# Will this change to a Trainium2 kernel pass its check?

The kernel runs 3 model parts in a row (jina, sd15, granite350) on the 8 cores of one Trainium2 chip. It is written with Tile and Bass and kept as a source tree under src/, which a build step joins into one file. The check builds it, runs it in the instruction-level simulator with the race detector on, and compares the outputs with a reference. The source before the change passes.

## The change

~~~diff
--- a/src/common/stream.py
+++ b/src/common/stream.py
@@ -1,3 +1,7 @@
+def blocks(tensor, dst, src, width=256):
+    n = dst.shape[-1]
+    cut = lambda ap, a: ap[:, a : min(n, a + width)] if len(ap.shape) == 2 else ap[:, :, a : min(n, a + width)]
+    return [(tensor, cut(dst, a), cut(src, a)) for a in range(0, n, width)]
 class Stream:
     def __init__(self, k):
         self.k = k
--- a/src/granite/load.py
+++ b/src/granite/load.py
@@ -1,3 +1,4 @@
+from src.common.stream import blocks
 from src.granite.config import PAIRS
 TILED = "(t p) c -> p t c"
 STEP = PAIRS // 4
@@ -13,5 +14,5 @@
 def weights(k, names, after):
     t = k.granite
     tensors = {"q": t.wq, "k": t.wk, "v": t.wv, "o": t.wo, "gate": t.w_gate, "up": t.w_up, "down": t.w_down}
-    k.stream.load("g_load_w", [_weight(k, tensors[x], x) for x in names], after=after)
+    k.stream.load("g_load_w", [load for x in names for load in blocks(*_weight(k, tensors[x], x))], after=after)
 
--- a/src/jina/attend.py
+++ b/src/jina/attend.py
@@ -50,20 +50,15 @@
         s.dve(k.dve.tensor_scalar(out=diag[:], in0=k.const.eye[:], scalar1=t.inv[b][:], scalar2=None, op0=ALU.mult))
 def turn(k, u):
     t, b, b4, b5, pt, diag = k.jina, u.b, k.ps.b4, k.ps.b5, k.jina.pt[u.d], k.jina.diag[u.d]
-    with Section(k, "j_turn", pt, b4) as s:
+    with Section(k, "j_turn", pt) as s:
         at = lambda j: slice(128 * j, 128 * j + 128)
-        for j in range(4):
-            last = mm.turn(k, b4[:, at(j)], t.p[b][:, at(j)], diag[:])
-        n = s.pe(last)
-        k.act.wait_ge(s.PE, n)
-        s.act(k.act.copy(out=pt[:, 0:512], in_=b4[:]))
-        for j in range(2):
-            last = mm.turn(k, b5[:, at(j)], t.p[b][:, at(4 + j)], diag[:])
-        s.out(s.PE, s.pe(last), t.p[b], diag, b5)
-def leave(k, u):
-    pt, b5 = k.jina.pt[u.d], k.ps.b5
-    with Section(k, "j_leave", pt, b5) as s:
-        s.dve(k.dve.tensor_copy(out=pt[:, 512:768], in_=b5[:, 0:256]))
+        for bank, first, count in ((b4, 0, 4), (b5, 4, 2)):
+            for j in range(count):
+                last = mm.turn(k, bank[:, at(j)], t.p[b][:, at(first + j)], diag[:])
+            n = s.pe(last)
+            k.act.wait_ge(s.PE, n)
+            s.out(s.ACT, s.act(k.act.copy(out=pt[:, 128 * first : 128 * (first + count)], in_=bank[:, 0 : 128 * count])), bank)
+        s.out(s.PE, n, t.p[b], diag)
 def mix(k, u):
     t, p, pt, half = k.jina, u.p, k.jina.pt[u.d], u.p.part.half
     bank = k.ps.b6 if u.c == 2 else k.ps.b7
@@ -77,11 +72,7 @@
         blocks = 128 // half
         dst = p.mix[:, blocks * u.i : blocks * (u.i + 1), :]
         split = lambda ap: ap.rearrange("p (s i) -> p s i", i=half)
-        if u.c == 1:
-            k.act.wait_ge(s.PE, n)
-            s.act(k.act.activation(out=dst[:, :, 0:half], in_=split(bank[:, 0:128]), func=ACT.Identity, bias=vectors.column(k, "jina_b_v", 0, 128)))
-        else:
-            k.dve.wait_ge(s.PE, n)
-            bias = vectors.column(k, "jina_b_v", 1, 64)
-            s.dve(k.dve.tensor_scalar(out=dst[0:64, :, half : 2 * half], in0=split(out), scalar1=bias, scalar2=None, op0=ALU.add))
+        k.act.wait_ge(s.PE, n)
+        part, src, rows = (dst[:, :, 0:half], bank[:, 0:128], 128) if u.c == 1 else (dst[0:64, :, half : 2 * half], out, 64)
+        s.act(k.act.activation(out=part, in_=split(src), func=ACT.Identity, bias=vectors.column(k, "jina_b_v", u.c - 1, rows)))
 
--- a/src/jina/load.py
+++ b/src/jina/load.py
@@ -1,4 +1,5 @@
 from concourse import bass
+from src.common.stream import blocks
 TILED = "(t p) c -> p t c"
 def _weight(k, w, x):
     return w, w[:], k.ins[f"jina_w_{x}"][:, :].rearrange(TILED, p=128)
@@ -22,7 +23,8 @@
             loads.append((t.xo, t.xo[at : at + p.half, :], rows[bass.ds(k.pid, 1), parity][0]))
             at += p.half
     wo = ins["jina_w_o"][:, :].rearrange("(g r) f -> r g f", r=192)
-    loads += [(t.wo_ab, t.wo_ab[:], wo[0:128]), (t.wo_c, t.wo_c[0:64], wo[128:192])]
-    loads += [_weight(k, w, x) for w, x in ((t.w_gate, "gate"), (t.w_up, "up"), (t.w_down, "down"))]
+    loads += blocks(t.wo_ab, t.wo_ab[:], wo[0:128]) + blocks(t.wo_c, t.wo_c[0:64], wo[128:192])
+    for w, x in ((t.w_gate, "gate"), (t.w_up, "up"), (t.w_down, "down")):
+        loads += blocks(*_weight(k, w, x))
     k.stream.load("j_load_own", loads)
 
--- a/src/jina/qkv.py
+++ b/src/jina/qkv.py
@@ -24,9 +24,13 @@
         for f in range(6):
             last = mm.turn(k, bank[:, 128 * f : 128 * f + 128], t.x[i][:, 128 * f : 128 * f + 128], k.const.eye[:])
         n = s.pe(last)
-        k.dve.wait_ge(s.PE, n)
-        src = bank[:, 0:768].rearrange("p (f r) -> p f r", f=6)
-        free.append((s.DVE, s.dve(k.dve.tensor_copy(out=t.x_t[:, :, 128 * i : 128 * i + 128], in_=src))))
+        dst, src = t.x_t[:, :, 128 * i : 128 * i + 128], bank[:, 0:768].rearrange("p (f r) -> p f r", f=6)
+        if i % 2:
+            k.act.wait_ge(s.PE, n)
+            free.append((s.ACT, s.act(k.act.copy(out=dst, in_=src))))
+        else:
+            k.dve.wait_ge(s.PE, n)
+            free.append((s.DVE, s.dve(k.dve.tensor_copy(out=dst, in_=src))))
 def _features(k, ps, w, lo, hi, n):
     t = k.jina
     for a in range(0, n, 512):
--- a/src/schedule.py
+++ b/src/schedule.py
@@ -88,8 +88,6 @@
             j_attend.scores(k, u[n + 1], pair[(n + 1) % 2])
         if n < 9:
             j_attend.weigh(k, u[n], pair[n % 2])
-        if n >= 2:
-            j_attend.leave(k, u[n - 2])
         if 1 <= n < 10:
             j_attend.invert(k, u[n - 1])
             j_attend.turn(k, u[n - 1])
@@ -109,8 +107,8 @@
     exchange.scatter(k, rest.mix_in[:], rest.mix[:], "side")
     ffn.table(k, ffn.TANH)
     j_mixer.add_bias(k, crit)
-    s_memory.make(k)
-    warm(k, ps.P0, 5)
+    _keys(k, 6, (ps.P0, 0), (ps.b4, 0), (ps.b5, 0))
+    warm(k, ps.P0, 3)
     there = token.new(k)
     banks = (ps.b7[:], 0), (ps.P1[:, 0:512], 0), (ps.P1[:, 512:1024], 1)
     ffn.whole(k, j_mixer.net(k, crit), (ps.P1, ps.b6, ps.b7), banks, there)
@@ -118,9 +116,8 @@
     g_load.past_keys(k, 1, None)
     ffn.table(k, ffn.LOGS)
     exchange.scatter(k, crit.sums[:], crit.all[:])
+    s_memory.make(k)
     exchange.gather(k, k.sd15.cross[:], k.sd15.pack[:], "side")
-    j_mixer.project(k, rest)
-    norm.center(k, j_mixer.job(k, rest, "a"))
     vectors.make(k, 1, ps.b4)
     j_mixer.total(k, crit)
     g_load.weights(k, "q", token.drop(k))
@@ -132,14 +129,13 @@
     drip = lambda n: lambda: _drip(k, n)
     _norm(k, s_own.first_job(k, crit.y_t), lambda: warm(k, ps.P1, 3, 512), lambda: None)
     exchange.gather(k, every, t.h[:].rearrange(FLAT))
-    norm.finish(k, j_mixer.job(k, rest, "a"))
+    j_mixer.project(k, rest)
+    norm.layer(k, j_mixer.job(k, rest, "a"))
     exchange.gather(k, rest.all[:], rest.x1_b[:].rearrange(FLAT), "side")
     s_own.residual(k, crit.y_t)
-    rows_out.turn(k, crit.y_t, crit.y, 6, 32, ps.P0)
-    turn(3)()
     s_own.scores(k)
     g_load.weights(k, "kv", token.drop(k))
-    turn(3)()
+    turn(4)()
     s_own.values(k)
     exchange.scatter(k, sums, every)
     k.drip = ffn.drip(k, j_mixer.net(k, rest))
@@ -148,7 +144,7 @@
     ffn.table(k, ffn.LOGS)
     s_cross.total(k)
     g_load.weights(k, "o", token.drop(k))
-    _norm(k, s_cross.job(k, "c"), drip(3), lambda: None)
+    norm.layer(k, s_cross.job(k, "c"))
     s_cross.add_bias(k, "sd15_b_co")
     s_cross.scores(k)
     ffn.table(k, ffn.TANH)
@@ -157,18 +153,19 @@
     ffn.table(k, ffn.LOGS)
     s_cross.project(k)
     g_keys.rotation(k)
-    _norm(k, s_cross.job(k, "m"), drip(3), lambda: None)
+    norm.layer(k, s_cross.job(k, "m"))
+    rows_out.turn(k, crit.y_t, crit.y, 6, 32, ps.P0)
     exchange.gather(k, every, t.h[:].rearrange(FLAT))
     rows_out.send(k, "j_crit", crit.y, 32, 768, k.outs[0][0:256, :])
     ffn.table(k, ffn.TANH)
     s_cross.add_bias(k, "sd15_b_down")
     j_mixer.add_bias(k, rest)
-    drip(9)()
+    drip(12)()
     there = token.new(k)
     ffn.whole(k, s_feed.net(k), (ps.P1, ps.b6, ps.b7), ((ps.b7[:], 0), (ps.P1[:, 0:512], 0), (ps.P1[:, 512:1024], 1)), there)
     g_load.past_values(k, 0, 3, there)
     exchange.scatter(k, sums, every)
-    drip(9)()
+    drip(12)()
     ffn.table(k, ffn.LOGS)
     s_feed.total(k)
     g_load.past_values(k, 3, 4, token.drop(k))
@@ -177,16 +174,16 @@
     t, ps, rest, crit = k.granite, k.ps, k.jina.rest, k.jina.crit
     every, sums = t.all[:, :, 0:128], t.sums[:, :, 0:128]
     g_project.start(k, k.sd15.y_t)
-    _keys(k, 4, (ps.P0, 0), (ps.b7, 0))
+    _keys(k, 2, (ps.P0, 0), (ps.b7, 0))
     norm.rms(k, g_project.job(k, "a"))
     _keys(k, 2, (ps.P0, 0), (ps.b7, 0))
     g_project.project(k)
-    _keys(k, 4, (ps.P0, 0), (ps.b7, 0))
-    _drip(k, 4)
+    _keys(k, 2, (ps.P0, 0), (ps.b7, 0))
+    _drip(k, 3)
     g_attend.scores(k)
-    _drip(k, 5)
+    _drip(k, 6)
     g_attend.weights(k)
-    _drip(k, 60)
+    _drip(k, 9)
     exchange.scatter(k, rest.sums[:], rest.all[:], "side")
     g_attend.values(k)
     rows_out.turn(k, k.sd15.y_t, k.sd15.y, 5, 32, ps.P0)
--- a/src/sd15/load.py
+++ b/src/sd15/load.py
@@ -1,3 +1,4 @@
+from src.common.stream import blocks
 TILED = "(t p) c -> p t c"
 def memory(k):
     t, ins = k.sd15, k.ins
@@ -12,11 +13,11 @@
 def cross(k, after):
     t, (_, _, cq) = k.sd15, _weight(k, k.sd15.wcq, "cq")
     co = k.ins["sd15_w_co"][:, :].rearrange("(h e) c -> e h c", h=8)
-    k.stream.load("s_load_cross", [(t.wcq, t.wcq[:, :, 0:640], cq), (t.wco, t.wco[:], co)], after=after)
+    k.stream.load("s_load_cross", blocks(t.wcq, t.wcq[:, :, 0:640], cq) + blocks(t.wco, t.wco[:], co), after=after)
 def feed(k, after):
     t, down = k.sd15, k.ins["sd15_w_down"]
-    k.stream.load("s_load_feed", [
-        _weight(k, t.w_gate, "gate"), _weight(k, t.w_up, "up"),
-        (t.w_down, t.w_down[:, 0:2, :], down[0:256, :].rearrange(TILED, p=128)), (t.w_down, t.w_down[0:64, 2, :], down[256:320, :]),
-    ], after=after)
+    loads = [*blocks(*_weight(k, t.w_gate, "gate")), *blocks(*_weight(k, t.w_up, "up"))]
+    loads += blocks(t.w_down, t.w_down[:, 0:2, :], down[0:256, :].rearrange(TILED, p=128))
+    loads += blocks(t.w_down, t.w_down[0:64, 2, :], down[256:320, :])
+    k.stream.load("s_load_feed", loads, after=after)
 
~~~

## Review

The diff moves s_memory.make, j_mixer.project, rows_out.turn and several _keys calls inside src/schedule.py, and puts banks b4 and b5 into a new _keys call. Starting from those hunks: what order do the calls around them have before the change, and how does _keys use its banks?

~~~text
$ cat -n src/schedule.py | sed -n '28,107p'
28	    k.jina = j_plan.place(k.arena)
29	    k.sd15 = s_plan.place(k.arena, k.jina)
30	    k.granite = g_plan.place(k.arena, k.jina)
31	    k.vec_rows = vectors.table(jina.VECTORS, sd15.VECTORS + granite.VECTORS)
32	    with tc.manual_schedule():
33	        _begin(k)
34	        _jina(k)
35	        _sd15(k)
36	        _granite(k)
37	def _norm(k, job, gap, rest):
38	    norm.center(k, job)
39	    gap()
40	    norm.finish(k, job)
41	    rest()
42	def _begin(k):
43	    name = lambda layer: [n for n, _ in layer]
44	    t, ps = k.jina, k.ps
45	    j_load.keys(k)
46	    consts.make(k)
47	    k.dve.memset(k.sd15.wcq[:, :, 640:688], 0.0)
48	    k.dve.memset(t.wo_c[64:128], 0.0)
49	    for p in (t.crit, t.rest):
50	        k.dve.memset(p.mix[:], 0.0)
51	    k.pid = k.sp.partition_id()
52	    k.parity = k.sp.snap(k.pid & 1)
53	    j_load.positions(k)
54	    consts.load_own(k)
55	    j_load.others(k)
56	    vectors.load(k, name(jina.VECTORS)[:3], "act")
57	    ffn.table(k, ffn.LOGS)
58	    warm(k, ps.b7, 10)
59	    vectors.load(k, name(jina.VECTORS)[3:], "sp")
60	    j_qkv.turn(k)
61	    j_qkv.keys(k)
62	    consts.spread_own(k, ps.b6)
63	    j_attend.gaps(k)
64	    vectors.make(k, 0, ps.b7)
65	    j_load.own(k)
66	    s_load.memory(k)
67	    s_load.own(k, None)
68	    vectors.load(k, name(sd15.VECTORS + granite.VECTORS), "sp")
69	    g_keys.shift_table(k)
70	    s_load.cross(k, None)
71	    j_qkv.project(k)
72	    j_attend.biases(k)
73	    j_mixer.own_rows(k)
74	    g_load.past_keys(k, 0, None)
75	def _keys(k, n, *banks):
76	    for i in range(n):
77	        k.keys.send(banks[i % len(banks)])
78	def _drip(k, n):
79	    for _ in range(n):
80	        next(k.drip, None)
81	def _attention(k):
82	    crit, rest = k.jina.crit, k.jina.rest
83	    u = j_attend.units(crit, 0) + j_attend.units(rest, 3)
84	    pair = (k.ps.P0, k.ps.P1)
85	    j_attend.scores(k, u[0], pair[0])
86	    for n in range(11):
87	        if n < 8:
88	            j_attend.scores(k, u[n + 1], pair[(n + 1) % 2])
89	        if n < 9:
90	            j_attend.weigh(k, u[n], pair[n % 2])
91	        if n >= 2:
92	            j_attend.leave(k, u[n - 2])
93	        if 1 <= n < 10:
94	            j_attend.invert(k, u[n - 1])
95	            j_attend.turn(k, u[n - 1])
96	        if n >= 2:
97	            j_attend.mix(k, u[n - 2])
98	        if n == 4:
99	            exchange.scatter(k, crit.mix_in[:], crit.mix[:])
100	def _jina(k):
101	    t, ps = k.jina, k.ps
102	    crit, rest = t.crit, t.rest
103	    k.keys = g_keys.drip(k)
104	    next(k.keys)
105	    _attention(k)
106	    j_mixer.project(k, crit)
107	    _norm(k, j_mixer.job(k, crit, "a"), lambda: warm(k, ps.P1, 3, 512), lambda: warm(k, ps.P1, 2, 512))
~~~

These lines show k.keys as a generator fed by send, and the crit projection at line 106, after the hunk that removes leave and before the hunk that moves s_memory.make; the body of warm was not shown. From the same hunks: in which order do the remaining _keys, _drip, s_memory.make, weights and exchange calls stand?

~~~text
$ cat -n src/schedule.py | sed -n '107,186p'
107	    _norm(k, j_mixer.job(k, crit, "a"), lambda: warm(k, ps.P1, 3, 512), lambda: warm(k, ps.P1, 2, 512))
108	    exchange.gather(k, crit.all[:], crit.x1_b[:].rearrange(FLAT))
109	    exchange.scatter(k, rest.mix_in[:], rest.mix[:], "side")
110	    ffn.table(k, ffn.TANH)
111	    j_mixer.add_bias(k, crit)
112	    s_memory.make(k)
113	    warm(k, ps.P0, 5)
114	    there = token.new(k)
115	    banks = (ps.b7[:], 0), (ps.P1[:, 0:512], 0), (ps.P1[:, 512:1024], 1)
116	    ffn.whole(k, j_mixer.net(k, crit), (ps.P1, ps.b6, ps.b7), banks, there)
117	    s_load.feed(k, there)
118	    g_load.past_keys(k, 1, None)
119	    ffn.table(k, ffn.LOGS)
120	    exchange.scatter(k, crit.sums[:], crit.all[:])
121	    exchange.gather(k, k.sd15.cross[:], k.sd15.pack[:], "side")
122	    j_mixer.project(k, rest)
123	    norm.center(k, j_mixer.job(k, rest, "a"))
124	    vectors.make(k, 1, ps.b4)
125	    j_mixer.total(k, crit)
126	    g_load.weights(k, "q", token.drop(k))
127	    _norm(k, j_mixer.job(k, crit, "m"), lambda: warm(k, ps.P1, 3, 512), lambda: None)
128	def _sd15(k):
129	    t, ps, rest, crit = k.sd15, k.ps, k.jina.rest, k.jina.crit
130	    every, sums = t.all[:, :, 0:160], t.sums[:, :, 0:160]
131	    turn = lambda n: lambda: _keys(k, n, (ps.P0, 0), (ps.b4, 0), (ps.b5, 0))
132	    drip = lambda n: lambda: _drip(k, n)
133	    _norm(k, s_own.first_job(k, crit.y_t), lambda: warm(k, ps.P1, 3, 512), lambda: None)
134	    exchange.gather(k, every, t.h[:].rearrange(FLAT))
135	    norm.finish(k, j_mixer.job(k, rest, "a"))
136	    exchange.gather(k, rest.all[:], rest.x1_b[:].rearrange(FLAT), "side")
137	    s_own.residual(k, crit.y_t)
138	    rows_out.turn(k, crit.y_t, crit.y, 6, 32, ps.P0)
139	    turn(3)()
140	    s_own.scores(k)
141	    g_load.weights(k, "kv", token.drop(k))
142	    turn(3)()
143	    s_own.values(k)
144	    exchange.scatter(k, sums, every)
145	    k.drip = ffn.drip(k, j_mixer.net(k, rest))
146	    ffn.table(k, ffn.TANH)
147	    drip(9)()
148	    ffn.table(k, ffn.LOGS)
149	    s_cross.total(k)
150	    g_load.weights(k, "o", token.drop(k))
151	    _norm(k, s_cross.job(k, "c"), drip(3), lambda: None)
152	    s_cross.add_bias(k, "sd15_b_co")
153	    s_cross.scores(k)
154	    ffn.table(k, ffn.TANH)
155	    drip(3)()
156	    s_cross.values(k)
157	    ffn.table(k, ffn.LOGS)
158	    s_cross.project(k)
159	    g_keys.rotation(k)
160	    _norm(k, s_cross.job(k, "m"), drip(3), lambda: None)
161	    exchange.gather(k, every, t.h[:].rearrange(FLAT))
162	    rows_out.send(k, "j_crit", crit.y, 32, 768, k.outs[0][0:256, :])
163	    ffn.table(k, ffn.TANH)
164	    s_cross.add_bias(k, "sd15_b_down")
165	    j_mixer.add_bias(k, rest)
166	    drip(9)()
167	    there = token.new(k)
168	    ffn.whole(k, s_feed.net(k), (ps.P1, ps.b6, ps.b7), ((ps.b7[:], 0), (ps.P1[:, 0:512], 0), (ps.P1[:, 512:1024], 1)), there)
169	    g_load.past_values(k, 0, 3, there)
170	    exchange.scatter(k, sums, every)
171	    drip(9)()
172	    ffn.table(k, ffn.LOGS)
173	    s_feed.total(k)
174	    g_load.past_values(k, 3, 4, token.drop(k))
175	    g_load.weights(k, ("gate", "up", "down"), None)
176	def _granite(k):
177	    t, ps, rest, crit = k.granite, k.ps, k.jina.rest, k.jina.crit
178	    every, sums = t.all[:, :, 0:128], t.sums[:, :, 0:128]
179	    g_project.start(k, k.sd15.y_t)
180	    _keys(k, 4, (ps.P0, 0), (ps.b7, 0))
181	    norm.rms(k, g_project.job(k, "a"))
182	    _keys(k, 2, (ps.P0, 0), (ps.b7, 0))
183	    g_project.project(k)
184	    _keys(k, 4, (ps.P0, 0), (ps.b7, 0))
185	    _drip(k, 4)
186	    g_attend.scores(k)
~~~

The lines show 3+3+4+2+4 = 16 key sends, and s_memory.make before s_load.feed, g_load.past_keys and crit.sums scatter at 112-120; the change places it after them. The diff's call s_memory.make leads here: which tiles does it read and write, on which engines and banks?

~~~text
$ cat -n src/sd15/memory.py | sed -n '1,60p'
1	from src.common import mm
2	from src.common.section import Section
3	from src.sd15.config import MEM, WIDTH
4	def make(k):
5	    t, eye, wide, b4 = k.sd15, k.const.eye, k.ps.P0, k.ps.b4
6	    with Section(k, "s_memory", t.mem, t.mem_t, t.wck, t.wcv, t.pack, eye, wide, b4) as s:
7	        z = s.dve(k.dve.memset(t.pack[:], 0.0))
8	        for f in range(6):
9	            last = mm.turn(k, wide[:, 128 * f : 128 * f + 128], t.mem[:, 128 * f : 128 * f + 128], eye[:])
10	        n = s.pe(last)
11	        k.dve.wait_ge(s.PE, n)
12	        d = s.dve(k.dve.tensor_copy(out=t.mem_t[:], in_=wide[:, 0:768].rearrange("p (f r) -> p f r", f=6)))
13	        k.pe.wait_ge(s.DVE, d)
14	        keys, values = b4[0:WIDTH, 0:MEM], b4[:, MEM : MEM + WIDTH]
15	        mm.acc(k, keys, ((t.wck[:, f, :], t.mem_t[:, f, :]) for f in range(6)))
16	        n = s.pe(mm.acc(k, values, ((t.mem_t[:, f, :], t.wcv[:, f, :]) for f in range(6))))
17	        k.dve.wait_ge(s.PE, n)
18	        k.dve.wait_ge(s.DVE, z)
19	        s.dve(k.dve.tensor_copy(out=t.pack[0:WIDTH, 0:MEM], in_=keys))
20	        s.dve(k.dve.tensor_copy(out=t.pack[:, MEM : MEM + WIDTH], in_=values))
~~~

The call k.sd15 = s_plan.place at schedule.py:29 shows where the tiles of the moved s_memory.make are placed; the previous lines did not show offsets. Where does src/sd15/plan.py place its sources, its results and the feed weights of s_load.feed?

~~~text
$ cat -n src/sd15/plan.py | sed -n '1,60p'
1	from types import SimpleNamespace
2	from src.common.arena import F32
3	from src.sd15.config import D, HEADS, KEYS, MEM, ROWS, TILES, WIDTH
4	def place(arena, jina):
5	    t = SimpleNamespace(all=jina.crit.all, sums=jina.crit.sums, big=jina.crit.big, hid=jina.crit.hid, y=jina.y_s)
6	    w = arena.region("sd15_weights")
7	    t.wcq = w.place("s_wcq", [128, TILES, D + 48])
8	    t.wco = w.place("s_wco", [WIDTH, HEADS, D])
9	    t.wq, t.wk, t.wv = (w.place(f"s_w{x}", [128, TILES, WIDTH]) for x in "qkv")
10	    t.wo = w.place("s_wo", [WIDTH, D])
11	    t.w_gate, t.w_up = (w.place(f"s_w_{x}", [128, TILES, 320]) for x in ("gate", "up"))
12	    t.w_down = w.place("s_w_down", [128, 3, D])
13	    m = arena.region("sd15_memory")
14	    t.mem, t.mem_t = m.place("s_mem", [128, 768]), m.place("s_mem_t", [128, 6, 128])
15	    t.wck, t.wcv = (m.place(f"s_wc{x}", [128, 6, WIDTH]) for x in "kv")
16	    t.pack = m.place("s_pack", [128, MEM + WIDTH])
17	    t.cross = arena.consts.place("s_cross", [128, 8, MEM + WIDTH])
18	    _rows(t, arena.region("sd15_rows"))
19	    _attention(t, arena.region("jina_rows", jina.crit.scratch))
20	    return t
21	def _attention(t, r):
22	    t.qk, t.v_t = r.place("s_qk", [WIDTH, 2 * KEYS]), r.place("s_v_t", [WIDTH, KEYS])
23	    t.v = r.place("s_v", [128, 2, WIDTH])
24	    t.p, t.pt = r.place("s_p", [128, 2, KEYS]), r.place("s_pt", [128, 2, KEYS])
25	    t.mix = r.place("s_mix", [WIDTH, KEYS])
26	def _rows(t, r):
27	    t.x = r.place("s_x", [128, TILES, ROWS], F32)
28	    t.c, t.w = (r.place(f"s_{x}", [128, TILES, ROWS], F32) for x in "cw")
29	    t.h, t.q, t.z_b, t.y_t = (r.place(f"s_{x}", [128, TILES, ROWS]) for x in ("h", "q", "z_b", "y_t"))
30	    t.r = r.place("s_r", [128, 2, ROWS], F32)
31	    t.diag = [r.place(f"s_diag{i}", [128, 128]) for i in range(2)]
32	    t.low, t.neg, t.sum, t.inv = (r.place(f"s_{x}", [128, 2], F32) for x in ("low", "neg", "sum", "inv"))
33	    t.cross_q, t.cross_mix = (r.place(f"s_cross_{x}", [WIDTH, HEADS * ROWS]) for x in ("q", "mix"))
~~~

The plan puts s_mem, s_mem_t, s_wck, s_wcv and s_pack into a region named sd15_memory, and the feed weights into another, sd15_weights; no offsets were shown. arena.region leads to the import in line 2: at which bytes does each region of src/common/arena.py start and end, and which regions share them?

~~~text
$ cat -n src/common/arena.py | sed -n '1,60p'
1	from types import SimpleNamespace
2	from concourse import mybir
3	F32, BF16 = mybir.dt.float32, mybir.dt.bfloat16
4	SIZE = 212768
5	BANK = 512
6	KB = 1024
7	MAP = {
8	    "const": (0, 6),
9	    "jina_weights": (6, 27),
10	    "granite_feed": (6, 12),
11	    "tokens": (33, 0.25),
12	    "jina_rows": (33.25, 59.75),
13	    "jina_attn": (93, 66),
14	    "sd15_rows": (93, 6.25),
15	    "granite_past": (99.25, 16),
16	    "granite_wq": (119, 16),
17	    "granite_wo": (135, 16),
18	    "granite_wkv": (151, 8),
19	    "sd15_weights": (159, 31),
20	    "granite_values": (159, 16),
21	    "granite_rows": (176, 13),
22	    "granite_rotation": (206, 1.75),
23	    "granite_keys": (190, 16),
24	    "sd15_memory": (190, 6),
25	}
26	class Region:
27	    def __init__(self, arena, start, size):
28	        self.arena, self.start, self.size, self.used = arena, start, size, 0
29	    def place(self, name, shape, dtype=BF16):
30	        nbytes = 4 if dtype == F32 else 2
31	        for n in shape[1:]:
32	            nbytes *= n
33	        at = self.used
34	        self.used = -(-(at + nbytes) // 32) * 32
35	        assert self.used <= self.size, f"{name}: {self.used} bytes, the region has {self.size}"
36	        return self.arena.nc.alloc_sbuf_tensor_at(name, list(shape), dtype, offset=self.arena.base + self.start + at)
37	class Arena:
38	    def __init__(self, nc):
39	        self.nc = nc
40	        self.base = -(-nc.sbuf_base // 32) * 32
41	        nc.alloc_sbuf_tensor("arena", [128, SIZE], mybir.dt.uint8)
42	        self.ps = SimpleNamespace()
43	        for i in range(2):
44	            setattr(self.ps, f"P{i}", nc.alloc_psum_tensor(f"P{i}", [128, 2 * BANK], F32))
45	        for i in range(4, 8):
46	            setattr(self.ps, f"b{i}", nc.alloc_psum_tensor(f"b{i}", [128, BANK], F32))
47	        self.consts, self.tokens = self.region("const"), self.region("tokens")
48	    def region(self, name, skip=0):
49	        start, size = (int(n * KB) for n in MAP[name])
50	        assert start + size <= SIZE, name
51	        return Region(self, start + skip, size - skip)
~~~

The map puts granite_keys at 190 KB for 16 KB and sd15_memory at 190 KB for 6 KB, so they share bytes. The diff puts _keys(k, 6) before the moved s_memory.make, whose sources lie there. From schedule.py:103 g_keys.drip: which tiles and column ranges does each send write, and with which waits?

~~~text
$ cat -n src/granite/keys.py | sed -n '1,60p'
1	import numpy as np
2	from concourse import mybir
3	from src.common import mm, vectors
4	from src.common.section import Section
5	ALU = mybir.AluOpType
6	def drip(k):
7	    t, eye = k.granite, k.const.eye
8	    bank, at = yield
9	    for i in range(16):
10	        past, keys, first = t.past[i // 4], t.keys[i // 4], 4 * (i % 4)
11	        with Section(k, "g_keys", past, keys, eye, bank) as s:
12	            for j in range(4):
13	                last = mm.turn(k, bank[:, at + 128 * j : at + 128 * j + 128], past[:, first + j, :], eye[:])
14	            n = s.pe(last)
15	            dst, src = keys[:, first : first + 4, :].rearrange("p i c -> p (i c)"), bank[:, at : at + 512]
16	            if i % 2:
17	                k.act.wait_ge(s.PE, n)
18	                s.act(k.act.copy(out=dst, in_=src))
19	            else:
20	                k.dve.wait_ge(s.PE, n)
21	                s.dve(k.dve.tensor_copy(out=dst, in_=src))
22	        bank, at = yield
23	def shift_table(k):
24	    shift = np.zeros((128, 128), np.float32)
25	    for e in range(128):
26	        shift[e, e + 32 if e % 64 < 32 else e - 32] = 1.0 if e % 64 < 32 else -1.0
27	    table = k.nc.inline_tensor(shift, name="shift_table")
28	    k.stream.load("g_load_shift", [(k.granite.shift, k.granite.shift[:], table[:, :])])
29	def rotation(k):
30	    t, c = k.granite, k.const
31	    cos, sin = (vectors.column(k, f"granite350_{x}") for x in ("cos", "sin"))
32	    with Section(k, "g_rotation", t.rot, t.shift, t.q2, c.eye, c.vec[1]) as s:
33	        d = s.dve(k.dve.tensor_scalar(out=t.shift[:], in0=t.shift[:], scalar1=sin, scalar2=None, op0=ALU.mult))
34	        k.dve.wait_ge(s.DVE, d)
35	        s.dve(k.dve.scalar_tensor_tensor(out=t.rot[:], in0=c.eye[:], scalar=cos, in1=t.shift[:], op0=ALU.mult, op1=ALU.add))
36	        s.dve(k.dve.memset(t.q2[:], 0.0))
~~~

Send i copies transposed past rows into keys[i // 4] at rows 4*(i % 4), on ACT for odd i and DVE for even i, with a Section over past, keys, eye and bank, not over the sd15_memory tiles. The name t.keys in drip leads to its placement: in which order do the keys, past and region users lie?

~~~text
$ grep -rnE 'region\(|\.keys\b|\.past\b|^(WIDTH|MEM|PAIRS|D|TILES|HEADS|ROWS|KEYS)\b.*=|overlay|alias|t\.(mem|wck|wcv|pack)\b' src
src/schedule.py:45:    j_load.keys(k)
src/schedule.py:61:    j_qkv.keys(k)
src/schedule.py:77:        k.keys.send(banks[i % len(banks)])
src/schedule.py:103:    k.keys = g_keys.drip(k)
src/schedule.py:104:    next(k.keys)
src/common/arena.py:47:        self.consts, self.tokens = self.region("const"), self.region("tokens")
src/common/arena.py:48:    def region(self, name, skip=0):
src/jina/config.py:2:D, TILES, HIDDEN, HEAD = 768, 6, 384, 64
src/jina/plan.py:6:    _attention(t, arena.region("jina_attn"))
src/jina/plan.py:7:    w = arena.region("jina_weights")
src/jina/plan.py:11:    r = arena.region("jina_rows")
src/sd15/config.py:2:D, TILES, HEADS, WIDTH, ROWS, KEYS, MEM = 640, 5, 8, 80, 32, 256, 128
src/sd15/plan.py:6:    w = arena.region("sd15_weights")
src/sd15/plan.py:13:    m = arena.region("sd15_memory")
src/sd15/plan.py:14:    t.mem, t.mem_t = m.place("s_mem", [128, 768]), m.place("s_mem_t", [128, 6, 128])
src/sd15/plan.py:15:    t.wck, t.wcv = (m.place(f"s_wc{x}", [128, 6, WIDTH]) for x in "kv")
src/sd15/plan.py:16:    t.pack = m.place("s_pack", [128, MEM + WIDTH])
src/sd15/plan.py:18:    _rows(t, arena.region("sd15_rows"))
src/sd15/plan.py:19:    _attention(t, arena.region("jina_rows", jina.crit.scratch))
src/sd15/memory.py:6:    with Section(k, "s_memory", t.mem, t.mem_t, t.wck, t.wcv, t.pack, eye, wide, b4) as s:
src/sd15/memory.py:7:        z = s.dve(k.dve.memset(t.pack[:], 0.0))
src/sd15/memory.py:9:            last = mm.turn(k, wide[:, 128 * f : 128 * f + 128], t.mem[:, 128 * f : 128 * f + 128], eye[:])
src/sd15/memory.py:15:        mm.acc(k, keys, ((t.wck[:, f, :], t.mem_t[:, f, :]) for f in range(6)))
src/sd15/memory.py:16:        n = s.pe(mm.acc(k, values, ((t.mem_t[:, f, :], t.wcv[:, f, :]) for f in range(6))))
src/sd15/memory.py:19:        s.dve(k.dve.tensor_copy(out=t.pack[0:WIDTH, 0:MEM], in_=keys))
src/sd15/memory.py:20:        s.dve(k.dve.tensor_copy(out=t.pack[:, MEM : MEM + WIDTH], in_=values))
src/sd15/load.py:4:    loads = [(t.mem, t.mem[:], ins["sd15_mem"][:, :])]
src/sd15/load.py:5:    loads += [(w, w[:], ins[f"sd15_w_{x}"][:, :].rearrange(TILED, p=128)) for w, x in ((t.wck, "ck"), (t.wcv, "cv"))]
src/granite/config.py:2:D, TILES, B, KV, GROUP, HEADS, HEAD, PAST, PAIRS = 1024, 8, 16, 4, 4, 16, 64, 256, 64
src/granite/plan.py:6:    t.wq = arena.region("granite_wq").place("g_wq", [128, TILES, D])
src/granite/plan.py:7:    w = arena.region("granite_wkv")
src/granite/plan.py:9:    f = arena.region("granite_feed")
src/granite/plan.py:12:    past, keys, values = (arena.region(f"granite_{x}") for x in ("past", "keys", "values"))
src/granite/plan.py:14:    t.past = cut(past, "past")
src/granite/plan.py:15:    t.keys = cut(keys, "keys")
src/granite/plan.py:17:    t.wo = arena.region("granite_wo").place("g_wo", [128, TILES, D])
src/granite/plan.py:18:    r = arena.region("granite_rotation")
src/granite/plan.py:21:    _rows(t, arena.region("granite_rows"))
src/granite/attend.py:16:    with Section(k, "g_scores", *t.keys, t.q2, t.prod, t.st, *t.diag, t.low, t.high, c.eye, c.ones, ps.P1, ps.b6, ps.b7) as s:
src/granite/attend.py:21:            last = k.pe.matmul(out[:, :, b, heads], lhsT=t.keys[i // 16][:, i % 16, :], rhs=t.q2[:, :, b, heads], start=i == 0, stop=False, skip_group_check=True)
(42 lines in all)
~~~

The list shows t.past and t.keys both built by cut at granite/plan.py:12-15, while cut itself was not shown; no other tile is listed as reading s_mem beside memory.py. From cut and g_load.past_keys in schedule.py: how large is each part, in which order do they lie, and what does each past_keys call load?

~~~text
$ grep -rnE 'cut|past|stream\.load|^STEP|^def |for i in|lambda' src/granite
src/granite/config.py:5:    **{f"granite350_{x}_past": (ALL, None, None, None) for x in "kv"},
src/granite/feed.py:8:def _added(k, y):
src/granite/feed.py:11:def out_project(k):
src/granite/feed.py:19:def net(k):
src/granite/feed.py:23:        name="granite350", act="silu", tiles=TILES, widths=(128, 128), n=128, x=lambda f: x[:, f], every=t.all,
src/granite/feed.py:26:def total(k):
src/granite/project.py:7:def job(k, x):
src/granite/project.py:12:def start(k, y1):
src/granite/project.py:17:def project(k):
src/granite/project.py:31:        pair = lambda ap, w: ap.rearrange("p b (t w) -> p w b t", w=2)[:, w]
src/granite/project.py:32:        upper = lambda w: slice(64 * w, 64 * w + 64)
src/granite/project.py:33:        heads = lambda ap, n: ap.rearrange("p (t b) -> p b t", t=n)
src/granite/project.py:42:        quads = lambda ap: ap.rearrange("p b (h g) -> p (b h) g", g=4)
src/granite/plan.py:4:def place(arena, jina):
src/granite/plan.py:12:    past, keys, values = (arena.region(f"granite_{x}") for x in ("past", "keys", "values"))
src/granite/plan.py:13:    cut = lambda r, x: [r.place(f"g_{x}{i}", [128, PAIRS // 4, 128]) for i in range(4)]
src/granite/plan.py:14:    t.past = cut(past, "past")
src/granite/plan.py:15:    t.keys = cut(keys, "keys")
src/granite/plan.py:16:    t.values = cut(values, "values")
src/granite/plan.py:23:def _rows(t, r):
src/granite/plan.py:31:    t.diag = [r.place(f"g_diag{i}", [128, 128]) for i in range(2)]
src/granite/attend.py:8:def _views(k):
src/granite/attend.py:14:def scores(k):
src/granite/attend.py:18:        for i in range(PAIRS):
src/granite/attend.py:34:def weights(k):
src/granite/attend.py:50:def values(k):
src/granite/attend.py:53:        for i in range(PAIRS):
src/granite/attend.py:59:def _maxima(k, s, at, turned, rows):
src/granite/attend.py:70:def _normalize(k, s, n, m, mix, sums):
src/granite/attend.py:73:    quads = lambda ap: ap.rearrange("p (q g) -> p q g", g=4)
src/granite/attend.py:88:        pick = lambda ap: ap.rearrange("p (b t w) -> p w t b", b=B, w=2)[:, w]
src/granite/load.py:3:STEP = PAIRS // 4
src/granite/load.py:4:def _past(k, name, parts):
src/granite/load.py:5:    src = k.ins[f"granite350_{name}_past"][:, :, :, :].rearrange("b h (p a) e -> p (b h) (a e)", a=2)
src/granite/load.py:7:def _weight(k, w, name):
src/granite/load.py:9:def past_keys(k, half, after):
src/granite/load.py:10:    k.stream.load("g_load_keys", _past(k, "k", k.granite.past)[2 * half : 2 * half + 2], after=after)
src/granite/load.py:11:def past_values(k, first, last, after):
src/granite/load.py:12:    k.stream.load("g_load_values", _past(k, "v", k.granite.values)[first:last], after=after)
src/granite/load.py:13:def weights(k, names, after):
(49 lines in all)
~~~

Each key part is 128x16x128 in two bytes, 4096 bytes per partition, laid in order, and past_keys(k, 0) loads parts 0 and 1, enough for sends 0 to 5. Those sends hit offsets 0 to 6144 of 190 KB, over s_mem at 0 to 1536. Does Section order accesses itself?

~~~text
$ cat -n src/common/section.py | sed -n '1,70p'
1	class Section:
2	    def __init__(self, k, name, *used):
3	        self.used, self.ended, self.done, self.total = used, [], {}, {}
4	        self.PE, self.ACT, self.DVE, self.POOL = k.sems
5	        self._body = k.tc.tile_critical(name=name, done=self.done)
6	    def __enter__(self):
7	        self._body.__enter__()
8	        return self
9	    def __exit__(self, kind, *rest):
10	        if kind is None:
11	            for sem, n in self.total.items():
12	                self.done.setdefault((sem, n), []).extend(t[:] for t in self.used)
13	        return self._body.__exit__(kind, *rest)
14	    def out(self, sem, count, *tensors):
15	        self.done.setdefault((sem, count), []).extend(t[:] for t in tensors)
16	    def _count(self, sem, inst):
17	        inst.then_inc(sem, 1)
18	        self.total[sem] = self.total.get(sem, 0) + 1
19	        return self.total[sem]
20	    def pe(self, inst):
21	        return self._count(self.PE, inst)
22	    def act(self, inst):
23	        return self._count(self.ACT, inst)
24	    def dve(self, inst):
25	        return self._count(self.DVE, inst)
26	    def pool(self, inst):
27	        return self._count(self.POOL, inst)
~~~

Section hands its tiles and counts to tc.tile_critical and adds no ordering itself, so those lines do not show whether accesses are ordered by tile name or by address. The outcome of reading s_mem after the keys wrote its bytes rests on the library: where does lib/concourse detect reads of bytes that another tensor wrote, and where does it track critical sections?

~~~text
$ grep -rnE 'def tile_critical|stale|other tensor|another tensor|different tensor|belongs to|last_writer|uninitiali[sz]ed|unwritten|clobber|overwritten by|owned by|no longer' lib/concourse
(library or docs, not printed)
~~~

The list pointed to lib/concourse/tile_rust.pyi line 849 for tile_critical, but showed no detector of reads of another tensor's bytes. From the shared offsets just found: what do the pages say on aliased SBUF tensors and whether dependencies follow addresses?

~~~text
$ grep -rnE 'race detect|detector|alias|overlap|same bytes|alloc_sbuf_tensor_at|uninit|unwritten|another tensor|other tensor|tile_critical' docs
(library or docs, not printed)
~~~

The pages pointed to docs/trainium-docs/programming-models/02-tile.md line 48, which says of pool tiles placed with offset= that they may share bytes, and that the first write of such a tile is held until earlier-written tiles on its bytes have been used for the last time. From arena.py:36: does lib/concourse report a read of bytes another tensor wrote?

~~~text
$ grep -rnE 'alloc_sbuf_tensor_at|last wr(ote|itten)|(written|wrote|write) (by|through|of) (another|a different|other) |another (tensor|tile|buffer|allocation)('"'"'s|,| )|reads? .*(never|not) (been )?written|(read|reads) (of )?(uninit|unwritten|garbage)|overlap-kill|uninit_|use.after.free' lib/concourse
(library or docs, not printed)
~~~

The last lines, lib/concourse/bass_interp_rust.pyi 461-462, answer the question: by default a read raises when its bytes are unwritten or were last written through another tensor. That decides the memory hazard. Lines read do not close the drip total, the split loads, banks b4 and b5, or whether Tile orders raw overlapping tensors. Does the check of the changed kernel report a bad read?

## Verdict

1. The change puts _keys(k, 6) where s_memory.make stood (schedule.py:112) and moves s_memory.make behind the crit.sums scatter.
2. arena.py:23-24 start granite_keys and sd15_memory both at 190 KB. sd15/plan.py:14-15 puts s_mem at 0-1536, s_mem_t at 1536-3072, s_wck at 3072-4032 and s_wcv at 4032-4992 (width 80, two bytes).
3. granite/plan.py:13-15 gives 4096 bytes to each key part. keys.py:10-21 writes 4x128x2 = 1024 bytes per send, so six sends write 0-6144.
4. Before, make came ahead of the sends: make stood at 112, the first send at 139. Now the sends come first, and memory.py:9 reads s_mem after sends 0 and 1 took its bytes; s_wck and s_wcv are lost too. section.py:11-15 restores no contents; waits order accesses at best.
5. By bass_interp_rust.pyi:461-462, a read of bytes last written through another tensor raises by default, so the outcome is likely a bad read rather than wrong values. A data race report is open, since tracking of raw overlapping tensors was not read, but weighs less.
6. Source parts: load.py:10 loads past parts 0 and 1 at schedule.py:74, enough for six sends; 6+4+2+2+2 = 16 sends remain.
7. Open, weighed lower: drip steps 9+3+12+12+3+6+9 = 54 against an unread total; b4 and b5 sharing; moved ACT copies; split loads and their semaphores.

Forecast: bad read.

## The check

~~~text
tile_stack_jina_sd15_granite350.py: 36 modules, 1512 lines
E   concourse.bass_interp.WorkerFailure: Worker process crashed during simulation: 1 (exit code 1), 2 (exit code 1), 3 (exit code 1), 4 (exit code 1), 5 (exit code 1), 6 (exit code 1), 7 (exit code 1), 8 (exit code 1)
E   Worker 1 raised RuntimeError: Attempt to read data for sbuf tensor timed_kernel/s_mem_205 (id: 118) accessed memory that's potentially conflicting with
E     - timed_kernel/g_keys0_243 (debug: Some(OpDebugInfo(OpDebugInfoData { op_name: None, tensorizer_id: None, filename: Some("tile_stack_jina_sd15_granite350.py"), lineno: Some(39), bass_funcname: Some("common_arena__Region.place"), kernel_name: Some("test_tile_stack_jina_sd15_granite350:timed_kernel"), 
E    [len(self.mem_ids) = 195]
E   caused by RuntimeError: in instruction I-1369: OpDebugInfo(OpDebugInfoData { op_name: None, tensorizer_id: None, filename: Some("tile_stack_jina_sd15_granite350.py"), lineno: Some(201), bass_funcname: Some("common_mm__turn"), kernel_name: Some("test_tile_stack_jina_sd15_granite350:timed_kernel"), 
E   (The other workers' errors are in this exception's `raised`, and on stderr.)
1 failed
~~~

## Finding the cause

The check answers that a read of s_mem found bytes of g_keys0, as feared. The map shows the later part of granite_keys as a possible home for sd15_memory. From the moved j_mixer.project(k, rest), beside this cause: where does src/jina/plan.py place its tiles, and does anything other than the keys claim bytes above 190 KB?

~~~text
$ cat -n src/jina/plan.py | sed -n '1,60p'
1	from types import SimpleNamespace
2	from src.common.arena import F32
3	from src.jina.config import CRIT, D, HIDDEN, REST, TILES
4	def place(arena):
5	    t = SimpleNamespace(crit=SimpleNamespace(part=CRIT), rest=SimpleNamespace(part=REST))
6	    _attention(t, arena.region("jina_attn"))
7	    w = arena.region("jina_weights")
8	    t.wo_ab, t.wo_c = (w.place(f"j_wo_{x}", [128, 4, D]) for x in ("ab", "c"))
9	    t.w_gate, t.w_up = (w.place(f"j_w_{x}", [128, TILES, HIDDEN]) for x in ("gate", "up"))
10	    t.w_down = w.place("j_w_down", [128, HIDDEN // 128, D])
11	    r = arena.region("jina_rows")
12	    for p in (t.crit, t.rest):
13	        _rows(p, r)
14	        _feed(p, r)
15	    t.xo = r.place("j_xo", [96, D])
16	    t.xo_t = r.place("j_xo_t", [128, TILES, 96], F32)
17	    t.y_s = r.place("s_y", [32, 640])
18	    return t
19	def _attention(t, r):
20	    t.x = [r.place(f"j_x{i}", [128, D]) for i in range(6)]
21	    t.x_t = r.place("j_x_t", [128, TILES, D])
22	    t.wq, t.wk, t.wv = (r.place(f"j_w{x}", [128, TILES, 192]) for x in "qkv")
23	    at = r.used
24	    t.gap = r.place("j_gap", [128, 2, 640], F32)
25	    after, r.used = r.used, at
26	    third = r.place("j_s2", [128, D], F32), r.place("j_p2", [128, D])
27	    r.used = after
28	    t.slope = r.place("j_slope", [128, 3], F32)
29	    t.bias = [r.place(f"j_bias{c}", [128, 2, 640], F32) for c in range(3)]
30	    t.k_ab, t.k_c = r.place("j_k_ab", [128, D]), r.place("j_k_c", [64, D])
31	    t.q_ab, t.q_c = r.place("j_q_ab", [128, 384]), r.place("j_q_c", [64, 384])
32	    t.v = r.place("j_v", [128, 6, 192])
33	    t.s = [*(r.place(f"j_s{i}", [128, D], F32) for i in range(2)), third[0]]
34	    t.p = [*(r.place(f"j_p{i}", [128, D]) for i in range(2)), third[1]]
35	    t.pt = [r.place(f"j_pt{i}", [128, D]) for i in range(2)]
36	    t.diag = [r.place(f"j_diag{i}", [128, 128]) for i in range(2)]
37	    t.low, t.sum, t.inv = ([r.place(f"j_{x}{i}", [128, 1], F32) for i in range(3)] for x in ("low", "sum", "inv"))
38	def _rows(p, r):
39	    n, rows = p.part.name, p.part.rows
40	    p.mix = r.place(f"j_mix_{n}", [128, 8, rows])
41	    p.mix_in = r.place(f"j_mix_in_{n}", [128, 8, rows])
42	    p.x1 = r.place(f"j_x1_{n}", [128, TILES, rows], F32)
43	    p.x1_b = r.place(f"j_x1_b_{n}", [128, TILES, rows])
44	    p.all = r.place(f"j_all_{n}", [128, 8, TILES * rows])
45	    p.sums = r.place(f"j_sums_{n}", [128, 8, TILES * rows])
46	    p.y_t = r.place(f"j_y_t_{n}", [128, TILES, rows])
47	    p.y = r.place(f"j_y_{n}", [rows, D])
48	    p.z, p.c, p.w = (r.place(f"j_{x}_{n}", [128, TILES, rows], F32) for x in "zcw")
49	    p.z_b, p.q = (r.place(f"j_{x}_{n}", [128, TILES, rows]) for x in ("z_b", "q"))
50	    p.r = r.place(f"j_r_{n}", [128, 2, rows], F32)
51	def _feed(p, r):
52	    n, rows = p.part.name, p.part.count
53	    p.scratch = r.used
54	    p.big = [[r.place(f"j_f{i}{j}_{n}", [128, rows], F32) for i in range(3)] for j in range(2 if rows == 256 else 1)]
55	    p.hid = [r.place(f"j_hid{m}_{n}", [128, rows]) for m in range(3)]
~~~

The Jina plan answers that it uses regions below 159 KB, and the map lists the keys and sd15_memory from 190 to 206 KB. Beside this cause the drip total is still open, since the change cuts _drip(k, 60) to 9. From k.drip at schedule.py:145: at which lines does ffn.drip yield?

~~~text
$ grep -rnE 'yield|def drip|def layer|def center|def finish|count=|CRIT|REST\b|def warm|def whole|arena\.(region|consts|tokens)|range\(9\)' src
src/common/norm.py:9:def center(k, j):
src/common/norm.py:28:def finish(k, j):
src/common/norm.py:38:def layer(k, j):
src/common/warm.py:2:def warm(k, bank, n, at=0):
src/common/consts.py:8:    r = arena.consts
src/common/ffn.py:49:def whole(k, net, tensors, acc, token=None):
src/common/ffn.py:89:def drip(k, net):
src/common/ffn.py:99:                yield
src/common/ffn.py:108:            yield
src/common/token.py:4:    r = k.arena.tokens
src/jina/config.py:21:CRIT = Part("crit", 0, 256, (0,))
src/jina/config.py:22:REST = Part("rest", 256, 512, (1, 2))
src/jina/plan.py:3:from src.jina.config import CRIT, D, HIDDEN, REST, TILES
src/jina/plan.py:5:    t = SimpleNamespace(crit=SimpleNamespace(part=CRIT), rest=SimpleNamespace(part=REST))
src/jina/plan.py:6:    _attention(t, arena.region("jina_attn"))
src/jina/plan.py:7:    w = arena.region("jina_weights")
src/jina/plan.py:11:    r = arena.region("jina_rows")
src/sd15/plan.py:6:    w = arena.region("sd15_weights")
src/sd15/plan.py:13:    m = arena.region("sd15_memory")
src/sd15/plan.py:17:    t.cross = arena.consts.place("s_cross", [128, 8, MEM + WIDTH])
src/sd15/plan.py:18:    _rows(t, arena.region("sd15_rows"))
src/sd15/plan.py:19:    _attention(t, arena.region("jina_rows", jina.crit.scratch))
src/granite/plan.py:6:    t.wq = arena.region("granite_wq").place("g_wq", [128, TILES, D])
src/granite/plan.py:7:    w = arena.region("granite_wkv")
src/granite/plan.py:9:    f = arena.region("granite_feed")
src/granite/plan.py:12:    past, keys, values = (arena.region(f"granite_{x}") for x in ("past", "keys", "values"))
src/granite/plan.py:17:    t.wo = arena.region("granite_wo").place("g_wo", [128, TILES, D])
src/granite/plan.py:18:    r = arena.region("granite_rotation")
src/granite/plan.py:21:    _rows(t, arena.region("granite_rows"))
src/granite/keys.py:6:def drip(k):
src/granite/keys.py:8:    bank, at = yield
src/granite/keys.py:22:        bank, at = yield
~~~

The grep answers that ffn.drip has yields at lines 99 and 108; their loop bounds were not printed. The change gives 9+3+12+12+3+6+9 = 54 steps before the rest sums are scattered. From line 89: how many steps complete the generator and which banks does each step occupy?

~~~text
$ cat -n src/common/ffn.py | sed -n '49,112p'
49	def whole(k, net, tensors, acc, token=None):
50	    ps, n, units = k.ps, net.n, len(net.widths)
51	    banks = (ps.P1[:, 0:512], ps.P1[:, 512:1024], ps.b6[:])
52	    with Section(k, "ffn", *used(k, net, range(units)), net.down, *tensors, *([token] if token else [])) as s:
53	        at = []
54	        for m in range(units):
55	            gate, up = banks[m][:, 0:n], banks[m][:, n : 2 * n]
56	            _acc(k, net, net.gate, m, gate)
57	            p = s.pe(_acc(k, net, net.up, m, up))
58	            if token and m == 1:
59	                s.dve(k.dve.memset(token[:], 0.0))
60	            at.append(_silu(k, s, net, m, gate, up, p) if net.act == "silu" else _up(k, s, net, m, up, p, *_gate(k, s, net, m, gate, p)))
61	        per, done = 512 // n, [0] * len(acc)
62	        for h in range(units):
63	            k.pe.wait_ge(s.DVE, at[h])
64	            for i, (bank, free) in enumerate(acc):
65	                if free > h:
66	                    continue
67	                tiles = range(per * i, min(per * i + per, net.tiles))
68	                for unit in range(done[i], h + 1):
69	                    last = _sums(k, net, unit, tiles, bank)
70	                done[i] = h + 1
71	                if h == units - 1:
72	                    _leave(k, s, net, tiles, bank, s.pe(last), i % 2 == 0)
73	def _sums(k, net, unit, tiles, bank):
74	    n, w = net.n, net.widths[unit]
75	    for i, m in enumerate(tiles):
76	        last = k.pe.matmul(
77	            bank[:, n * i : n * i + n], lhsT=net.down[0:w, unit, 128 * m : 128 * m + 128], rhs=net.hid[unit][0:w, 0:n],
78	            start=unit == 0 and i == 0, stop=unit == len(net.widths) - 1, skip_group_check=True,
79	        )
80	    return last
81	def _leave(k, s, net, tiles, bank, at, on_act):
82	    src = bank[:, 0 : net.n * len(tiles)].rearrange("p (m r i) -> p m r i", m=len(tiles), r=8)
83	    dst = net.out[:, tiles[0] : tiles[-1] + 1]
84	    if at:
85	        (k.act if on_act else k.dve).wait_ge(s.PE, at)
86	    if on_act:
87	        return s.act(k.act.mul(dst, src, 0.5))
88	    return s.dve(k.dve.tensor_scalar(out=dst, in0=src, scalar1=0.5, scalar2=None, op0=ALU.mult))
89	def drip(k, net):
90	    ps = k.ps
91	    for m in range(len(net.widths)):
92	        for weights, bank, then in ((net.gate, ps.b4, _drip_gate), (net.up, ps.b5, _drip_up)):
93	            lo, w = sum(net.widths[:m]), net.widths[m]
94	            for f in range(net.tiles):
95	                with Section(k, "ffn_drip", net.every, weights, bank) as s:
96	                    s.pe(k.pe.matmul(bank[0:w], lhsT=weights[:, f, lo : lo + w], rhs=net.x(f), start=f == 0, stop=f == net.tiles - 1, skip_group_check=True))
97	                if f == net.tiles - 1:
98	                    then(k, net, m)
99	                yield
100	    for m in range(net.tiles):
101	        bank = (ps.b4, ps.b5)[m % 2]
102	        for unit in range(len(net.widths)):
103	            with Section(k, "ffn_drip", net.hid[unit], net.down, bank) as s:
104	                s.pe(_sums(k, net, unit, (m,), bank[:]))
105	            if unit == len(net.widths) - 1:
106	                with Section(k, "ffn_leave", net.every, bank) as s:
107	                    _leave(k, s, net, (m,), bank[:], None, m % 2 == 0)
108	            yield
109	def _drip_gate(k, net, m):
110	    g, q, u = net.tmp[m % len(net.tmp)]
111	    with Section(k, "ffn_gate", g, q, u, vectors.tile_of(k, f"{net.name}_b_gate"), k.ps.b4) as s:
112	        _gate(k, s, net, m, k.ps.b4[:], None)
~~~

The loops answer 3*2*6 + 6*3 = 54 steps if widths holds three units of 128 (384 hidden), exactly the new count, so that total would suffice. The drip now stands at 9 instead of 12 steps when s_cross.scores begins, with b5 half summed. Which other sections write banks b4, b5 or P0?

~~~text
$ grep -rnE '\bb4\b|\bb5\b|ps\.P0|widths=' src
src/schedule.py:84:    pair = (k.ps.P0, k.ps.P1)
src/schedule.py:110:    _keys(k, 6, (ps.P0, 0), (ps.b4, 0), (ps.b5, 0))
src/schedule.py:111:    warm(k, ps.P0, 3)
src/schedule.py:121:    vectors.make(k, 1, ps.b4)
src/schedule.py:128:    turn = lambda n: lambda: _keys(k, n, (ps.P0, 0), (ps.b4, 0), (ps.b5, 0))
src/schedule.py:157:    rows_out.turn(k, crit.y_t, crit.y, 6, 32, ps.P0)
src/schedule.py:177:    _keys(k, 2, (ps.P0, 0), (ps.b7, 0))
src/schedule.py:179:    _keys(k, 2, (ps.P0, 0), (ps.b7, 0))
src/schedule.py:181:    _keys(k, 2, (ps.P0, 0), (ps.b7, 0))
src/schedule.py:189:    rows_out.turn(k, k.sd15.y_t, k.sd15.y, 5, 32, ps.P0)
src/schedule.py:201:    rows_out.turn(k, rest.y_t, rest.y, 6, 64, ps.P0)
src/common/ffn.py:92:        for weights, bank, then in ((net.gate, ps.b4, _drip_gate), (net.up, ps.b5, _drip_up)):
src/common/ffn.py:101:        bank = (ps.b4, ps.b5)[m % 2]
src/common/ffn.py:111:    with Section(k, "ffn_gate", g, q, u, vectors.tile_of(k, f"{net.name}_b_gate"), k.ps.b4) as s:
src/common/ffn.py:112:        _gate(k, s, net, m, k.ps.b4[:], None)
src/common/ffn.py:114:    with Section(k, "ffn_up", *net.tmp[m % len(net.tmp)], net.hid[m], vectors.tile_of(k, f"{net.name}_b_up"), k.ps.b5) as s:
src/common/ffn.py:115:        _up(k, s, net, m, k.ps.b5[:], None, None, None)
src/jina/mixer.py:8:    return (k.ps.P1, k.ps.b6) if p.part.first == 0 else (k.ps.P0, k.ps.b5)
src/jina/mixer.py:53:        name="jina", act="gelu", tiles=TILES, widths=(128, 128, 128), n=8 * p.part.rows, x=lambda f: x[:, f], every=p.all,
src/jina/attend.py:52:    t, b, b4, b5, pt, diag = k.jina, u.b, k.ps.b4, k.ps.b5, k.jina.pt[u.d], k.jina.diag[u.d]
src/jina/attend.py:55:        for bank, first, count in ((b4, 0, 4), (b5, 4, 2)):
src/jina/qkv.py:7:    with Section(k, "j_turn_x", *t.x, t.x_t, k.const.eye, k.ps.P0, k.ps.P1) as s:
src/jina/qkv.py:11:    with Section(k, "j_keys", t.x_t, t.wk, k.ps.P0) as s:
src/jina/qkv.py:12:        s.pe(_features(k, k.ps.P0, t.wk, 0, 128, 768))
src/jina/qkv.py:15:    used = (t.x_t, t.wq, t.wk, t.wv, t.k_ab, t.k_c, t.q_ab, t.q_c, t.v, k.const.vec[0], ps.P0, ps.P1, ps.b4, ps.b5, ps.b6, ps.b7)
src/jina/qkv.py:21:        bank = (k.ps.P0, k.ps.P1)[i % 2]
src/jina/qkv.py:43:    s.dve(k.dve.tensor_scalar(out=t.k_ab[:], in0=ps.P0[:, 0:768], scalar1=col("jina_b_k", 0, 128), scalar2=None, op0=ALU.add))
src/jina/qkv.py:44:    n = s.pe(_features(k, ps.b4, t.wq, 0, 128, 384))
src/jina/qkv.py:46:    q = s.dve(k.dve.tensor_scalar(out=t.q_ab[:], in0=ps.b4[:, 0:384], scalar1=col("jina_b_q", 0, 128), scalar2=0.125, op0=ALU.add, op1=ALU.mult))
src/jina/qkv.py:50:    n = s.pe(_features(k, ps.b5, t.wq, 128, 192, 384))
src/jina/qkv.py:52:    s.dve(k.dve.tensor_scalar(out=t.q_c[:], in0=ps.b5[0:64, 0:384], scalar1=col("jina_b_q", 1, 64), scalar2=0.125, op0=ALU.add, op1=ALU.mult))
src/jina/qkv.py:53:    for i, bank in enumerate((ps.b6, ps.b7, ps.b4)):
src/jina/qkv.py:54:        if bank is ps.b4:
src/sd15/feed.py:12:        name="sd15", act="gelu", tiles=TILES, widths=(128, 128, 64), n=256, x=lambda f: x[:, f], every=t.all,
src/sd15/memory.py:5:    t, eye, wide, b4 = k.sd15, k.const.eye, k.ps.P0, k.ps.b4
src/sd15/memory.py:6:    with Section(k, "s_memory", t.mem, t.mem_t, t.wck, t.wcv, t.pack, eye, wide, b4) as s:
src/sd15/memory.py:14:        keys, values = b4[0:WIDTH, 0:MEM], b4[:, MEM : MEM + WIDTH]
src/granite/feed.py:23:        name="granite350", act="silu", tiles=TILES, widths=(128, 128), n=128, x=lambda f: x[:, f], every=t.all,
~~~

The grep answers that, of b4 and b5, the rest mixer lists P0 and b5 at mixer.py:8, ffn.py drips on both, and no line printed names them for s_cross. The cause is shared bytes: sends 0 to 9 stand before _granite and reach 10*1024 = 10240 bytes, up to 200 KB. Does the check pass with sd15_memory at 200 KB?

The message names a read of s_mem at common_mm__turn whose bytes were last written through g_keys0. The read is memory.py:9. In arena.py, granite_keys is (190, 16) and sd15_memory was (190, 6), so both start at one byte. plan.py puts s_mem at 0-1536 of that region, and keys.py:15-21 copies 4*128*2 = 1024 bytes per send; sends 0 and 1 therefore cover all of s_mem. The change set this off at schedule.py:110, where _keys(k, 6, ...) took the place of s_memory.make, while make went behind the crit.sums scatter. Before, make ran ahead of the first send. Six sends reach 6144 bytes, so s_mem_t, s_wck, s_wcv and s_pack were hit as well.

~~~diff
--- a/src/common/arena.py
+++ b/src/common/arena.py
@@ -21,7 +21,7 @@
     "granite_rows": (176, 13),
     "granite_rotation": (206, 1.75),
     "granite_keys": (190, 16),
-    "sd15_memory": (190, 6),
+    "sd15_memory": (200, 6),
 }
 class Region:
     def __init__(self, arena, start, size):
~~~

With sd15_memory at 200-206 KB, sends 0 to 9 end at 200 KB and leave its tiles whole; sends 10 to 15 come in _granite, after the gather of s_pack. The read of s_mem likely finds its own bytes, and the check likely passes with the new call order kept.

~~~text
tile_stack_jina_sd15_granite350.py: 36 modules, 1512 lines
Relative error of output 0 in the simulator: 3.980e-03
Relative error of output 1 in the simulator: 7.103e-03
Relative error of output 2 in the simulator: 7.402e-03
1 passed
~~~

## Why

In src/common/arena.py, granite_keys and sd15_memory both started at 190 KB. The change put _keys(k, 6, ...) ahead of s_memory.make in src/schedule.py. Each send in src/granite/keys.py copies 4*128*2 = 1024 bytes per partition, so sends 0 and 1 cover s_mem, the first 1536 bytes of sd15_memory. The transpose in src/sd15/memory.py then read s_mem, and the check reported a conflict with g_keys0. Moving only sd15_memory to 200 KB, with the new call order kept, made the check pass. The runs do not isolate the other tiles of sd15_memory. Here the read of s_mem failed where key sends wrote its bytes before s_memory.make read them, and held where that read preceded the sends or the sends ahead of it wrote other bytes.

Read before the verdict: src/schedule.py:28-107, src/schedule.py:107-186, src/sd15/memory.py:1-60, src/sd15/plan.py:1-60, src/common/arena.py:1-60, src/granite/keys.py:1-60, src/common/section.py:1-70.
